# Will this change to a Trainium2 kernel pass its check?

The kernel runs 3 model parts in a row (gemma, jetmoe, whisper) on the 8 cores of one Trainium2 chip. It is written with Tile and Bass and kept as a source tree under src/, which a build step joins into one file. The check builds it, runs it in the instruction-level simulator with the race detector on, and compares the outputs with a reference. The source before the change passes.

## The change

~~~diff
--- a/src/gemma/body.py
+++ b/src/gemma/body.py
@@ -57,15 +57,16 @@
     play(k, order, STAGES, steps)
 def projection_and_norm(k):
     order = """
-        share:0:y a3 o1 a3* o1* load_up warm:4:4 residual:0 share:1:y o2 input:0 share:0:x o2* share:2:y residual:1 o3
-        input:1 share:1:x o3* share:3:y warm:4:4 residual:2
+        share:0:y a3 o1 a3* o1* load_up share:1:y warm:4:6 residual:0 o2 input:0 share:0:x o2* residual:1 o3 share:2:y
+        input:1 share:1:x o3*
     """
     play(k, order, STAGES, k.steps)
 def first_units(k):
     k.hidden_tiles()
     steps = tokens(k, s=mlp_scale) | {f"u{t}": gate_up(k, 0, t, t) for t in range(NT)}
     order = """
-        u0 input:2 share:2:x u0 residual:3 u0 s0 input:3 share:3:x load_second u1 s0* u0* u1 s1 u1 s1* u1* u2 u2 u2 s2
+        u0 share:3:y residual:2 u0 input:2 share:2:x residual:3 u0 s0 input:3 share:3:x load_second u1 s0* u0* u1 s1 u1
+        s1* u1* u2 u2 u2 s2
     """
     play(k, order, STAGES, steps)
     load_gate_up(k, 2, None)
~~~

## Review

The diff moves share:3:y and residual:2 from the first order string in src/gemma/body.py to the second, reorders other share, residual and input steps within the strings, turns one warm:4:4 into warm:4:6 and drops the other. This look reads the whole of that region of the file: which functions do share, residual, input and o2* name, and what do play and STAGES do with the order?

~~~text
$ cat -n src/gemma/body.py | sed -n '1,80p'
1	from src.common.exchange import open_exchange
2	from src.common.hw import ACT, DVE, P
3	from src.common.order import play, run
4	from src.common.products import keep_warm
5	from src.common.vectors import one_plus
6	from src.gemma.attention import attend
7	from src.gemma.config import KD, NT
8	from src.gemma.down import down, finish, make_gain, send_x1
9	from src.gemma.loads import (
10	    load_attention, load_down, load_first_up, load_gate_up, load_owned_gain,
11	)
12	from src.gemma.mlp import gate_up, gate_up_pipeline
13	from src.gemma.oproj import make_gains, mlp_input, mlp_scale, output_projection, residual, share
14	from src.gemma.qkv import (
15	    input_scale, input_stats, load_tables, make_mask, project_k, project_q, project_v, rotary_tables, rotate_k,
16	    transpose_x,
17	)
18	def x_on_dve(k, t):
19	    transpose_x(k, t, range(3), DVE)
20	def x_on_both(k, t):
21	    transpose_x(k, t, (0, 1), DVE)
22	    transpose_x(k, t, (2,), ACT)
23	def load_up(k):
24	    load_first_up(k, k.projected)
25	def load_second_group(k):
26	    load_gate_up(k, 1, k.last_x1T)
27	STAGES = dict(
28	    warm=keep_warm, x=x_on_dve, xx=x_on_both, stats=input_stats, scale=input_scale, rotate=rotate_k,
29	    gains=make_gains, load_up=load_up, share=share, residual=residual, input=mlp_input,
30	    load_second=load_second_group,
31	)
32	def tokens(k, **stages):
33	    return {f"{name}{t}": stage(k, t) for name, stage in stages.items() for t in range(NT)}
34	def prologue(k):
35	    received = [*k.k_raw, *k.v, *k.mixT, k.rows, *k.shares, *k.h_main, *k.h_rest]
36	    k.ex = open_exchange(k, received, 24, 6, "a")
37	    load_attention(k)
38	    k.program.rank(DVE)
39	    k.c.make_ones()
40	    load_tables(k)
41	    k.program.rank(ACT)
42	    k.c.make_zeros()
43	    keep_warm(k, 9, 7)
44	    k.c.make_identity()
45	    make_mask(k)
46	    k.ga = one_plus(k, "mid", "ga", k.ga_raw[:], [P, KD])
47	    k.c.make_identity32()
48	    play(k, "x:0 stats:0 warm:4:4 xx:1 stats:1 scale:0", STAGES)
49	def attention(k):
50	    k.steps = steps = tokens(k, q=project_q, a=attend, o=output_projection)
51	    for u in range(2):
52	        steps |= {f"k{u}": project_k(k, u), f"v{u}": project_v(k, u), f"rot{u}": rotary_tables(k, u)}
53	    order = """
54	        k0* v0* xx:2 xx:3 stats:2 stats:3 rot0 k1* rot0* rotate:0 scale:1 v1* rot1
55	        q0* rot1* q1 a0 q1* a0 q2 a1 a0* rotate:1 q2* a1 q3 q3 gains a1* a2 q3* o0 a2 a3 o0* a2*
56	    """
57	    play(k, order, STAGES, steps)
58	def projection_and_norm(k):
59	    order = """
60	        share:0:y a3 o1 a3* o1* load_up warm:4:4 residual:0 share:1:y o2 input:0 share:0:x o2* share:2:y residual:1 o3
61	        input:1 share:1:x o3* share:3:y warm:4:4 residual:2
62	    """
63	    play(k, order, STAGES, k.steps)
64	def first_units(k):
65	    k.hidden_tiles()
66	    steps = tokens(k, s=mlp_scale) | {f"u{t}": gate_up(k, 0, t, t) for t in range(NT)}
67	    order = """
68	        u0 input:2 share:2:x u0 residual:3 u0 s0 input:3 share:3:x load_second u1 s0* u0* u1 s1 u1 s1* u1* u2 u2 u2 s2
69	    """
70	    play(k, order, STAGES, steps)
71	    load_gate_up(k, 2, None)
72	    load_down(k)
73	    load_owned_gain(k)
74	    play(k, "u3 s2* u2* u3 s3 u3 s3* u3*", STAGES, steps)
75	    k.ex.settle()
76	    k.free("w0", "mix")
77	def other_units(k, between):
78	    for n in range(NT, 3 * NT):
79	        g, t = divmod(n, NT)
80	        gate_up_pipeline(k, g, t, n)
~~~

Against lines 58-70, which are the source before the change, the diff moves share:1:y ahead of warm, and share:3:y with residual:2 behind hidden_tiles and the first u0 step; play itself lies in src/common/order.py by line 3. Line 13 takes share, residual, mlp_input and mlp_scale from src/gemma/oproj.py. Which tiles, banks and semaphores do these stages read and write?

~~~text
$ cat -n src/gemma/oproj.py | sed -n '1,80p'
1	import concourse.bass as bass
2	from src.common.hw import ALU, BF16, DVE, P
3	from src.common.norms import rsqrt_of_parts, rsqrt_of_rows, share_row, square_sum
4	from src.common.products import accumulate, combine, scaled_sum, take_blocks, take_scaled, transpose_all
5	from src.common.vectors import TokenRow, feature_blocks, one_plus, spread
6	from src.gemma.config import COLS, EPS, ROOT_D
7	def make_gains(k):
8	    k.g_a2 = one_plus(k, "mid", "g_a2", spread(k, k.g2_raw[:], "gain_a")[:], [P, COLS])
9	    k.gm = one_plus(k, "mid", "gm", k.gm_raw[:], [P, 2])
10	    k.gr = one_plus(k, "mid", "gr", k.gr_raw[:], [16, 2])
11	def mine(k, t, n):
12	    at = 6 + "yx".index(n)
13	    return k.r[t][:, at : at + 1]
14	def share(k, t, n):
15	    if n == "x":
16	        k.ex.gather(k.shares[t][:], mine(k, t, n))
17	        return
18	    at = 32 * t
19	    k.last_row = share_row(k, mine(k, t, n), k.row[at : at + 1, :], k.rows[at : at + 8, :], k.ex)
20	def mean_share(k, values, total):
21	    square_sum(k.nc, values, total, k.junk[:, 0 : values.shape[1]], ROOT_D)
22	def output_projection(k, t):
23	    y = k.psum("y", [P, COLS], turn=t)
24	    pairs = [(k.mixT[t][:, i // 2, i % 2, :], k.wo[:, i, :]) for i in range(16)]
25	    accumulate(k.nc, y[:], pairs[:8], stop=False)
26	    yield
27	    k.projected = accumulate(k.nc, y[:], pairs[8:], start=False)
28	    mean_share(k, y[:], mine(k, t, "y"))
29	    combine(k.nc, k.yg[t][:], y[:], k.g_a2[:], ALU.mult)
30	def scale(k, t, n):
31	    if n == "y":
32	        return rsqrt_of_rows(k, "sum_y", k.rows, slice(32 * t, 32 * t + 8), k.r[t][:, 0:2], EPS)
33	    r = k.r[t][:, 2:3]
34	    rsqrt_of_parts(k.nc, r, k.shares[t][:, :, 0], EPS, k.added[t][:], k.c.minus_half[:])
35	    return r
36	def residual(k, t):
37	    r = scale(k, t, "y")
38	    scaled_sum(k.nc, k.x1[:, t, :], k.yg[t][:], r, k.x[t][:, bass.ds(k.program.rank(DVE) * COLS, COLS)])
39	    mean_share(k, k.x1[:, t, :], mine(k, t, "x"))
40	def mlp_input(k, t):
41	    nc, ident = k.nc, k.c.ident[:]
42	    main, rest = feature_blocks(k.x1[:, t, 0:256], 2), feature_blocks(k.x1[:, t, 256:288], 2)
43	    ps = k.psum("x1T", [P, 4, P], BF16)
44	    transpose_all(nc, ident, [(ps[:, j, :], main[:, j, :]) for j in range(2)])
45	    transpose_all(nc, ident, [(ps[0:16, 2 + j, :], rest[:, j, :]) for j in range(2)])
46	    a, b = k.x1T[t]
47	    take_blocks(nc, DVE, a, ps[:, 0:2, :], k.gm)
48	    k.ex.everyone(k.h_main[t][:].rearrange("p (R j) q -> p R j q", j=2), a[:], "R p j q -> S p R j q")
49	    for j in range(2):
50	        k.last_x1T = take_scaled(nc, DVE, b[:, j, :], ps[0:16, 2 + j, :], k.gr[:, j : j + 1])
51	    k.ex.gather_in_turn(k.h_rest[t][:], b[:])
52	def mlp_scale(k, t):
53	    row, r = TokenRow(k, "r2", [k.diag[:, n, :] for n in range(2)]), scale(k, t, "x")
54	    row.diagonal(r)
55	    row.remainder(r)
56	    yield
57	    row.spread()
58	    row.keep(k.r2[:, t, :], DVE)
~~~

Lines 14-39 show share of y calling share_row on k.rows and setting k.last_row, and residual calling rsqrt_of_rows under the name sum_y; line 50 sets k.last_x1T. Candidate hazards: the sum_y PSUM bank, the reuse of k.row, and the exchange semaphore order. Line 3 points to src/common/norms.py: how do share_row and rsqrt_of_rows allocate, signal and wait?

~~~text
$ cat -n src/common/norms.py | sed -n '1,70p'
1	from src.common.hw import ACT, AF, ALU, AX, P
2	from src.common.products import product, take
3	def square_sum(nc, values, total, junk, root=None):
4	    how = {} if root is None else dict(scale=root)
5	    return nc.scalar.activation(out=junk, in_=values, func=AF.Square, accum_out=total, **how)
6	def power(nc, out, values, minus_half):
7	    nc.gpsimd.tensor_tensor(out=out, in0=values, in1=minus_half, op=ALU.pow)
8	def rsqrt_of_parts(nc, out, parts, eps, scratch, minus_half):
9	    n = parts.shape[1]
10	    nc.vector.tensor_scalar(
11	        out=scratch[:, 1 : n + 1], in0=parts, scalar1=1.0, scalar2=eps, op0=ALU.mult, op1=ALU.add,
12	        accum_out=scratch[:, 0:1],
13	    )
14	    power(nc, out, scratch[:, 0:1], minus_half)
15	def share_row(k, column, row, rows, exchange):
16	    ps = k.psum("row", [1, P])
17	    product(k.nc, ps[:], column, k.c.ident32[:])
18	    written = take(k.nc, ACT, row, ps[:])
19	    exchange.gather_rows(rows, row)
20	    return written
21	def rsqrt_of_rows(k, use, rows, eight, out, eps):
22	    ps = k.psum(use, [P, 1])
23	    product(k.nc, ps[:], rows[eight, :], k.c.ones32[eight, 0:1])
24	    k.nc.vector.tensor_scalar_add(out[:, 0:1], ps[:], eps)
25	    power(k.nc, out[:, 1:2], out[:, 0:1], k.c.minus_half[:])
26	    return out[:, 1:2]
27	def rsqrt_by_root(nc, out, squares, width, eps, scratch):
28	    nc.scalar.activation(out=scratch, in_=squares, func=AF.Sqrt, scale=1.0 / width, bias=eps)
29	    nc.vector.reciprocal(out, scratch)
30	def rsqrt_by_exp(nc, out, variance, **eps):
31	    nc.scalar.activation(out=out, in_=variance, func=AF.Ln, scale=1.0, **eps)
32	    nc.scalar.activation(out=out, in_=out, func=AF.Exp, scale=-0.5)
33	def mean_and_variance(nc, values, out, stats, cuts):
34	    for n, (lo, hi) in enumerate(zip(cuts, cuts[1:])):
35	        last = nc.vector.bn_stats(out=stats[:, n, :], in_=values[:, lo:hi])
36	    nc.vector.bn_aggr(out=out, in_=stats)
37	    return last
38	def center_and_scale(nc, out, values, mean, rstd, parts=2):
39	    width = values.shape[1] // parts
40	    for lo in range(0, width * parts, width):
41	        nc.vector.tensor_scalar(
42	            out=out[:, lo : lo + width], in0=values[:, lo : lo + width], scalar1=mean, scalar2=rstd,
43	            op0=ALU.subtract, op1=ALU.mult,
44	        )
45	def sum_of_parts(nc, out, parts):
46	    nc.vector.tensor_reduce(out=out, in_=parts.rearrange("t r c -> t c r"), axis=AX, op=ALU.add)
47	def variance_of_sums(nc, minus_mean, mean_square, mean, variance, eps):
48	    nc.vector.tensor_scalar(out=mean, in0=minus_mean, scalar1=-1.0, scalar2=None, op0=ALU.mult)
49	    nc.vector.scalar_tensor_tensor(
50	        out=variance, in0=minus_mean, scalar=mean, in1=mean_square, op0=ALU.mult, op1=ALU.add
51	    )
52	    nc.vector.tensor_scalar(out=variance, in0=variance, scalar1=0.0, scalar2=eps, op0=ALU.max, op1=ALU.add)
~~~

Line 19 of src/gemma/oproj.py sets k.last_row and line 50 sets k.last_x1T, both dependent on the order of the moved stages; the diff moves the last share of y. Who reads last_row, last_x1T, sum_y, and where are row, rows, yg, hidden_tiles and the mid and PSUM banks placed?

~~~text
$ grep -rnE 'last_row|last_x1T|sum_y|hidden_tiles|k\.rows?\b|"rows?"|"yg|"x1T"|"gate|yg\b|"mix"|"w0"' src
src/jetmoe/body.py:56:    with section(k.tc, "gate") as done:
src/jetmoe/layer.py:29:        self.free("gates")
src/jetmoe/layer.py:54:        names = ("started", "tile3", "blocks", "gated", "upped", "filled", "summed", "taken", "sent", "spent")
src/jetmoe/layer.py:55:        super().__init__(k.sems, *names, **dict.fromkeys(("full", "cut", "turned", "rows"), N_GROUPS))
src/jetmoe/overflow.py:58:        gates=tile("gates", [P, E]), mine=tile("mine", [P, E], F32),
src/jetmoe/overflow.py:68:    dma(out=s["gates"][:], in_=k.ins["gates"][bass.ds(t0, P), :])
src/jetmoe/overflow.py:69:    combine(nc, s["mine"][:], s["gates"][:], k.is_mine[:], ALU.mult)
src/jetmoe/loads.py:8:    gates, rank = k.ins["gates"], k.program.rank(ACT)
src/jetmoe/loads.py:9:    k.gates, k.gates_own = k.tile("gates", "gates", [P, TB, E]), k.tile("gates", "gates_own", [OWN, E])
src/jetmoe/loads.py:10:    k.gT16 = k.tile("gates", "gT16", [P, ND])
src/whisper/self_attn.py:76:        mo = k.psum("mix", [P, 2, T])
src/whisper/self_attn.py:83:        mc = k.psum("mix", [32, T])
src/schedule.py:35:        gemma.free("late", "rows", "sums", "pair", "got", "parts", "x1_own")
src/gemma/down.py:37:        ps, how = k.psum("sum_y2", [P, 1])[:], {}
src/gemma/body.py:26:    load_gate_up(k, 1, k.last_x1T)
src/gemma/body.py:35:    received = [*k.k_raw, *k.v, *k.mixT, k.rows, *k.shares, *k.h_main, *k.h_rest]
src/gemma/body.py:65:    k.hidden_tiles()
src/gemma/body.py:76:    k.free("w0", "mix")
src/gemma/layer.py:25:        self.g_m2_raw = tile("rows", "g_m2_raw", [P, COLS])
src/gemma/layer.py:33:            self.keep_columns(name, 0, tile("w0", f"{name}0", [P, 16, GROUP]))
src/gemma/layer.py:39:        self.mixT = [tile("mix", f"mixT{t}", [P, N_CORES, 2, P]) for t in range(NT)]
src/gemma/layer.py:63:        self.yg = [tile("w2", f"yg{t}", [P, COLS], F32) for t in range(NT)]
src/gemma/layer.py:70:        self.row, self.rows = tile("mid", "row", [P, P], F32), tile("mid", "rows", [P, P], F32)
src/gemma/layer.py:78:        gate = tile("mid", "gate", [P, 3, P], F32)
src/gemma/layer.py:80:            {"gate": gate, "gelu": tile("mid", f"gelu{i}", [P, 3, P]), "up": tile("mid", f"up{i}", [P, 3, P])}
src/gemma/layer.py:83:    def hidden_tiles(self):
src/gemma/layer.py:94:        self.rows_out = [tile("rows", f"row_out{t}", [P, COLS]) for t in range(NT)]
src/gemma/layer.py:95:        token = tile("rows", "token", [P, OWN], F32)
src/gemma/layer.py:99:        self.same = tile("rows", "same", [P, N_CORES, OWN], F32)
src/gemma/mlp.py:5:NAMES = ("gate", "up")
src/gemma/mlp.py:14:        lambda: combine(nc, b["gate"][:], ps["gate"][:], r2, ALU.mult),
src/gemma/mlp.py:15:        lambda: nc.scalar.activation(out=b["gelu"][:], in_=b["gate"][:], func=AF.Gelu_apprx_tanh),
src/gemma/mlp.py:33:    with section(k.tc, f"gate_up{n}") as done:
src/gemma/mlp.py:35:        done(dve, 1, ps["gate"])
src/gemma/mlp.py:37:        done(act, 1, b["gate"])
src/gemma/plan.py:28:    gain_a=3, row=5, y=(2, 3), sum_y=0, x1T=0, r2=6,
src/gemma/plan.py:31:    y2=(0, 1, 2, 3, 4, 5), sum_y2=7,
src/gemma/attention.py:28:    mix = k.psum("mix", [P, 2, P])
src/gemma/oproj.py:19:    k.last_row = share_row(k, mine(k, t, n), k.row[at : at + 1, :], k.rows[at : at + 8, :], k.ex)
src/gemma/oproj.py:29:    combine(k.nc, k.yg[t][:], y[:], k.g_a2[:], ALU.mult)
(45 lines in all)
~~~

The sum_y, row and x1T uses map to PSUM banks at src/gemma/plan.py:28; sum_y and x1T both have bank 0. Line 63 of src/gemma/layer.py puts the yg tiles in region w2. Since residual reads yg and residual:2 now follows hidden_tiles, does hidden_tiles at line 83 free or reuse any region with yg, x1 or row?

~~~text
$ cat -n src/gemma/layer.py | sed -n '20,99p'
20	        self.wq = tile("w_in", "wq", [P, KD, HD])
21	        self.wk = tile("w_in", "wk", [P, KD, P])
22	        self.wv = tile("w_in", "wv", [P, KD, P])
23	        self.wo = tile("wo", "wo", [P, 16, COLS])
24	        self.g2_raw = tile("w1", "g2_raw", [1, COLS])
25	        self.g_m2_raw = tile("rows", "g_m2_raw", [P, COLS])
26	        self.gm_raw = tile("mid", "gm_raw", [P, 2])
27	        self.gr_raw = tile("mid", "gr_raw", [16, 2])
28	        self.w_rest = {
29	            name: [tile("wr", f"{name}_rest{n}", [P, 2, width]) for n, width in enumerate((GROUP, FC - GROUP))]
30	            for name in ("w_gate", "w_up")
31	        }
32	        for name in ("w_gate", "w_up"):
33	            self.keep_columns(name, 0, tile("w0", f"{name}0", [P, 16, GROUP]))
34	    def keep_columns(self, name, g, w):
35	        self.w_all[name, g], self.w_main[name, g] = w, [w[:, :, P * j : P * j + P] for j in range(3)]
36	    def attention_tiles(self):
37	        tile = self.tile
38	        self.xT = [tile("xT", f"xT{u}", [P, KD, 256]) for u in range(2)]
39	        self.mixT = [tile("mix", f"mixT{t}", [P, N_CORES, 2, P]) for t in range(NT)]
40	        self.h_main = [tile("h2", f"h_main{t}", [P, 16, P]) for t in range(NT)]
41	        self.h_rest = [tile("h2", f"h_rest{t}", [P, 2, P]) for t in range(NT)]
42	        self.cs = tile("w1", "cs", [P, 3, T])
43	        self.rot = tile("w1", "rot", [P, 2, NT, P])
44	        self.k_mine = [tile("w2", f"k_mine{u}", [P, 256]) for u in range(2)]
45	        self.v_mine = [tile("w2", f"v_mine{u}", [P, 2, P]) for u in range(2)]
46	        self.k_raw = [tile("w1", f"k_raw{u}", [P, 2, 256]) for u in range(2)]
47	        self.kT = [tile("w1", f"kT{u}", [P, 2, 256]) for u in range(2)]
48	        self.v = [tile("w1", f"v{u}", [P, 2, 2, P]) for u in range(2)]
49	        self.tmp_k = [tile("w1", f"tmp_k{i}", [P, 2, 256]) for i in range(2)]
50	        self.tmp_q = [tile("w1", f"tmp_q{i}", [P, 2, P]) for i in range(2)]
51	        self.q_raw = [tile("w1", f"q_raw{i}", [P, 2, P]) for i in range(2)]
52	        self.qT = [tile("w2", f"qT{t}", [P, 2, P]) for t in range(NT)]
53	        self.mix = [tile("w2", f"mix{t}", [P, 2, P]) for t in range(NT)]
54	        self.att = [
55	            {
56	                "th": tile("w2", f"th{i}", [P, 384], F32),
57	                "p": tile("w2", f"p{i}", [P, 384]),
58	                "pT": tile("w2", f"pT{i}", [P, 3, P]),
59	                "st": tile("mid", f"st{i}", [P, 8], F32),
60	            }
61	            for i in range(2)
62	        ]
63	        self.yg = [tile("w2", f"yg{t}", [P, COLS], F32) for t in range(NT)]
64	        self.junk = tile("late", "junk", [P, COLS])
65	        self.junk_x = tile("w2", "junk_x", [P, D])
66	        for name in ("sx", "sx_eps", "ra"):
67	            setattr(self, name, tile("mid", name, [P, NT], F32))
68	    def mlp_tiles(self):
69	        tile = self.tile
70	        self.row, self.rows = tile("mid", "row", [P, P], F32), tile("mid", "rows", [P, P], F32)
71	        self.shares = [tile("mid", f"shares{t}", [P, N_CORES, 1], F32) for t in range(NT)]
72	        self.added = [tile("mid", f"added{t}", [P, N_CORES + 1], F32) for t in range(NT)]
73	        self.r = [tile("late", f"r{t}", [P, 9], F32) for t in range(NT)]
74	        self.x1 = tile("late", "x1", [P, NT, COLS])
75	        self.x1T = [(tile("mid", f"x1T{t}", [P, 2, P]), tile("mid", f"x1r{t}", [16, 2, P])) for t in range(NT)]
76	        self.r2 = tile("mid", "r2", [P, NT, P], F32)
77	        self.diag = tile("mid", "diag", [P, 2, P])
78	        gate = tile("mid", "gate", [P, 3, P], F32)
79	        self.gu = [
80	            {"gate": gate, "gelu": tile("mid", f"gelu{i}", [P, 3, P]), "up": tile("mid", f"up{i}", [P, 3, P])}
81	            for i in range(2)
82	        ]
83	    def hidden_tiles(self):
84	        self.free("wo")
85	        self.hid = {(t, g): self.tile("hid", f"hid{t}{g}", [P, 3, P]) for t in range(NT) for g in range(NG)}
86	    def output_tiles(self):
87	        self.free("h2", "w2", "wr", "mid")
88	        tile = self.tile
89	        self.x1_own = tile("x1_own", "x1_own", [P, NT, COLS])
90	        self.got = [tile("got", f"got{t}", [P, N_CORES, COLS]) for t in range(NT)]
91	        self.parts = [tile("parts", f"part{i}", [P, D]) for i in range(2)]
92	        self.y2, self.pair = tile("sums", "y2", [P, COLS], F32), tile("pair", "pair", [P, 2, COLS], F32)
93	        self.next = [tile("next", f"next{t}", [P, D]) for t in range(NT)]
94	        self.rows_out = [tile("rows", f"row_out{t}", [P, COLS]) for t in range(NT)]
95	        token = tile("rows", "token", [P, OWN], F32)
96	        self.nc.vector.tensor_reduce(
97	            out=token[:], in_=self.c.ident32[:].rearrange("p (c i) -> p i c", i=OWN), axis=AX, op=ALU.add
98	        )
99	        self.same = tile("rows", "same", [P, N_CORES, OWN], F32)
~~~

Lines 83-87 of src/gemma/layer.py show hidden_tiles freeing wo alone, with yg in w2; k.x was not in those lines. What are the full bank and SBUF region plans, including the gate and up banks of u0 against bank 5 of row and bank 0 of sum_y and x1T?

~~~text
$ cat -n src/gemma/plan.py | sed -n '1,60p'
1	from src.common.arena import SLOT, area
2	REGIONS = dict(
3	    late=area("A", 0, 4416),
4	    rows=area("B"),
5	    mid=area("C"),
6	    x=area("D0"),
7	    xT=area("D1"),
8	    w_in=area("D2"),
9	    mix=area("D3"),
10	    wo=area("E"),
11	    h2=area("F"),
12	    wr=area("G"),
13	    w0=area("H0"),
14	    w1=area("H1"),
15	    w2=area("H2"),
16	    w_down=area("D0 D1 D2", 0, 41472),
17	    x1_own=area("D2", 15872, 2304),
18	    hid=area("E"),
19	    sums=area("C", 2 * SLOT, 1152),
20	    pair=area("H2", 0, 2304),
21	    got=area("F"),
22	    parts=area("G"),
23	    own=area("D0", 0, 4608),
24	    next=area("H2", 4736, 18432),
25	)
26	BANKS = dict(
27	    xT=(0, 1, 6), rot=7, k=2, v=3, q=(4, 5), scores=6, pT=1, mix=7,
28	    gain_a=3, row=5, y=(2, 3), sum_y=0, x1T=0, r2=6,
29	    gate=(4, 2), up=(5, 3),
30	    gate_pipe=(0, 2, 4), up_pipe=(1, 3, 5),
31	    y2=(0, 1, 2, 3, 4, 5), sum_y2=7,
32	)
~~~

Lines 26-32 of src/gemma/plan.py give bank 5 to row, (4, 2) to gate and (5, 3) to up, while sum_y and x1T share bank 0; hid shares area E with wo, and w2 and x are separate areas. The moved share:3:y takes row inside u0. In src/gemma/mlp.py, at which step does gate_up allocate the gate and up tiles, write them and read them last?

~~~text
$ cat -n src/gemma/mlp.py | sed -n '1,60p'
1	from src.common.hw import AF, ALU, P
2	from src.common.products import accumulate, combine
3	from src.common.sync import in_turn, section
4	from src.gemma.config import KD
5	NAMES = ("gate", "up")
6	def pairs(k, name, g, t, j):
7	    w, rest, f = k.w_main[f"w_{name}", g][j], k.w_rest[f"w_{name}"][g > 0], P * (3 * max(g - 1, 0) + j)
8	    main = [(w[:, kk, :], k.h_main[t][:, kk, :]) for kk in range(16)]
9	    return main + [(rest[:, kk, f : f + P], k.h_rest[t][:, kk, :]) for kk in range(KD - 16)]
10	def evacuation(k, ps, g, t, n):
11	    nc, b, h = k.nc, k.gu[n % 2], k.hid[t, g]
12	    r2 = k.r2[:, t : t + 1, :].to_broadcast([P, 3, P])
13	    return (
14	        lambda: combine(nc, b["gate"][:], ps["gate"][:], r2, ALU.mult),
15	        lambda: nc.scalar.activation(out=b["gelu"][:], in_=b["gate"][:], func=AF.Gelu_apprx_tanh),
16	        lambda: combine(nc, b["up"][:], ps["up"][:], r2, ALU.mult),
17	        lambda: combine(nc, h[:], b["gelu"][:], b["up"][:], ALU.mult),
18	    )
19	def gate_up(k, g, t, n):
20	    ps = {name: k.psum(name, [P, 3, P], turn=n) for name in NAMES}
21	    for j in range(3):
22	        for name in NAMES:
23	            accumulate(k.nc, ps[name][:, j, :], pairs(k, name, g, t, j))
24	        yield
25	    for step in evacuation(k, ps, g, t, n):
26	        step()
27	def gate_up_pipeline(k, g, t, n):
28	    nc = k.nc
29	    ps = {name: k.psum(name + "_pipe", [P, 3, P], turn=n) for name in NAMES}
30	    b, h = k.gu[n % 2], k.hid[t, g]
31	    pe, dve, act = k.sems.engines("pe", "dve", "act")
32	    scale_gate, gelu, scale_up, multiply = evacuation(k, ps, g, t, n)
33	    with section(k.tc, f"gate_up{n}") as done:
34	        done(pe, 2, *(k.w_all[f"w_{name}", g] for name in NAMES), *(rest[1] for rest in k.w_rest.values()), k.h_main[t], k.h_rest[t])
35	        done(dve, 1, ps["gate"])
36	        done(dve, 2, ps["up"], k.r2)
37	        done(act, 1, b["gate"])
38	        done(dve, 3, b["gelu"], b["up"], h)
39	        for name in NAMES:
40	            for j in range(3):
41	                last = accumulate(nc, ps[name][:, j, :], pairs(k, name, g, t, j))
42	            last.then_inc(pe, 1)
43	        in_turn(pe, [(nc.vector, scale_gate, dve)])
44	        in_turn(dve, [(nc.scalar, gelu, act)])
45	        in_turn(pe, [(nc.vector, scale_up, dve)], first=1)
46	        nc.vector.wait_ge(act, 1)
47	        in_turn(dve, [(nc.vector, multiply, dve)], first=1)
~~~

Lines 19-26 of src/gemma/mlp.py show gate and up allocated before the first yield and read last in evacuation after the third; with turn 0 up is in bank 5 while share:3:y allocates row there. Whether that closes, waits or overlaps depends on psum and on play. Where are psum, play, run, and the pools of banks defined?

~~~text
$ grep -rnE 'def psum|def (play|run|free|tile)\b|BANKS|tile_pool|space="PSUM"|\.release\(|bank' src
src/jetmoe/dispatch.py:17:def half_bank(k, h):
src/jetmoe/dispatch.py:18:    return k.bank[(0, 7)[h]][:].bitcast(BF16).rearrange("p (j t) -> p j t", j=ND // 2)
src/jetmoe/dispatch.py:21:    transpose_all(k.nc, k.c.ident[:], [(half_bank(k, j // 8)[:, j % 8, :], x[:, j, :]) for j in range(ND)])
src/jetmoe/dispatch.py:25:        take_blocks(k.nc, which, k.xT[:, js, ts(b, P)], half_bank(k, h), k.gT[:, js], wide=which == DVE)
src/jetmoe/dispatch.py:27:    return Sums(k.bank[1:], spans(ND + 2, PER_BANK), CAP, STRIDE)
src/jetmoe/down.py:6:from src.jetmoe.plan import CUT_BANKS, DOWN_BANKS, TURN_BANKS
src/jetmoe/down.py:9:    return Sums(k.bank, DOWN_BANKS, CAP, STRIDE)
src/jetmoe/down.py:31:    if which not in CUT_BANKS[g]:
src/jetmoe/down.py:33:    b, sums = CUT_BANKS[g][which], down_sums(k)
src/jetmoe/down.py:34:    at, n = DOWN_BANKS[b]
src/jetmoe/down.py:43:    nc.tensor.wait_ge(p.cut[g], len(CUT_BANKS[g]))
src/jetmoe/down.py:44:    if g and TURN_BANKS[g] == TURN_BANKS[g - 1]:
src/jetmoe/down.py:46:    for u, b in enumerate(TURN_BANKS[g]):
src/jetmoe/down.py:47:        tb = k.bank[b][:].bitcast(BF16)
src/jetmoe/down.py:56:    src, dst = k.bank[TURN_BANKS[g][u]][:].bitcast(BF16)[:, 0 : n * P], k.y_send[i][:, u, at : at + n * P]
src/jetmoe/body.py:2:from src.common.hw import ACT, AF, DVE, N_BANKS, N_CORES, P
src/jetmoe/body.py:63:        used = [k.hsT, k.hs_last, k.sg_last, k.rstd, k.c.ident, k.sg, k.hT, k.gT, k.slot_rstd, *k.bank]
src/jetmoe/body.py:69:        done(p.started, 1, k.hT, *k.bank, *k.ring.read())
src/jetmoe/body.py:76:        done(p.summed, TB, k.hid, k.c.zeros, *k.bank, *k.ring.read())
src/jetmoe/body.py:77:        done(p.upped, N_BANKS, k.sg, k.hT)
src/jetmoe/body.py:82:        done(p.rows[N_GROUPS - 1], 2, k.yw, k.c.ident, k.hid, *k.bank)
src/jetmoe/layer.py:1:from src.common.hw import BF16, F32, N_BANKS, N_CORES, P
src/jetmoe/layer.py:9:from src.jetmoe.plan import BANKS, REGIONS
src/jetmoe/layer.py:12:        super().__init__(program, "jetmoe", out, REGIONS, BANKS)
src/jetmoe/layer.py:23:        self.bank = self.map.hold(range(N_BANKS), [P, 512])
src/jetmoe/overflow.py:51:    def tile(name, shape, dtype=BF16, region="dense"):
src/jetmoe/overflow.py:77:        tb = k.bank[j % 2][:].bitcast(BF16)[:, 0:P]
src/jetmoe/overflow.py:86:        ps = k.bank[2 * m + 2][:, 0:P]
src/jetmoe/overflow.py:96:    ps = k.bank[6][:, 0:CHUNK]
src/jetmoe/overflow.py:110:        ps = k.bank[c][0:OWN, :]
src/jetmoe/shared.py:1:from src.common.hw import ACT, AF, ALU, BF16, N_BANKS, N_CORES, P, ts
src/jetmoe/shared.py:4:def shared_bank(k, b):
src/jetmoe/shared.py:5:    return k.bank[(0, 7)[b % 2]]
src/jetmoe/shared.py:7:    out = shared_bank(k, b)[:, 0 : 2 * FSL].rearrange("p (n f) -> p n f", n=2)
src/jetmoe/shared.py:10:    nc, bank = k.nc, shared_bank(k, b)
src/jetmoe/shared.py:15:    act = nc.scalar.activation(sg[:], bank[:, 0:FSL], AF.Silu, scale=rs)
src/jetmoe/shared.py:20:        hs[:].rearrange("p (j i) -> p j i", j=FSJ), by_block(bank[:, FSL : 2 * FSL]), rs, by_block(sg[:]),
src/jetmoe/shared.py:26:    return k.bank[6][:].bitcast(BF16)[:, 2 * (STRIDE + 2) : 2 * (STRIDE + 2) + 2 * P]
src/jetmoe/shared.py:51:    return k.bank[N_BANKS - 1][:, 512 - DSL : 512]
src/jetmoe/plan.py:37:BANKS = dict(route=6, weigh=7)
(123 lines in all)
~~~

The result was cut at 40 of 123 lines and did not show the definitions of psum, play or run; it did show REGIONS and BANKS passed to the base class, and self.map.hold called, in src/jetmoe/layer.py. Narrowed to src/common: where are psum, turn and the bank tiles allocated, and what releases them?

~~~text
$ grep -rnE 'def (psum|play|run|hold|bank|take|open|free|close|drop)\b|self\.psum|\bpsum\b|tile_pool|alloc_|\brelease|\bturn\b' src/common
src/common/sync.py:9:            self.held[name] = self.tc.alloc_semaphore(name)
src/common/products.py:14:def take(nc, which, dst, src):
src/common/products.py:43:def turned(k, use, srcs, turn=0):
src/common/products.py:45:    ps = k.psum(use, [cols, len(srcs), rows], BF16, turn)
src/common/products.py:48:def turn_into(k, dst, use, srcs, which=DVE, turn=0):
src/common/products.py:49:    return take(k.nc, which, dst, turned(k, use, srcs, turn)[:])
src/common/products.py:51:    ps = into if into is not None else k.psum(bank, [P, 2 * ZEROS])
src/common/arena.py:32:    def __init__(self, sbuf, psum):
src/common/arena.py:33:        self.sbuf, self.psum = sbuf, psum
src/common/arena.py:42:    def release(self, owner):
src/common/arena.py:44:    def bank(self, bank, shape, dtype, name):
src/common/arena.py:49:        return self.psum.tile(list(shape), dtype, name=f"{name}_{self.banks}", offset=bank * BANK)
src/common/arena.py:60:    def free(self, *regions):
src/common/arena.py:63:            self.arena.release((self.layer, region))
src/common/arena.py:64:    def close(self):
src/common/arena.py:67:    def hold(self, banks, shape, dtype=F32):
src/common/arena.py:74:    def bank(self, use, shape, dtype=F32, turn=0):
src/common/arena.py:76:        bank = banks if isinstance(banks, int) else banks[turn % len(banks)]
src/common/stream.py:17:        self.turn = 0
src/common/stream.py:23:                    slot, self.turn = self.turn, (self.turn + 1) % SLOTS
src/common/order.py:1:def run(steps, count=None):
src/common/order.py:9:def play(k, order, stages, steps=(), background=None):
src/common/vectors.py:12:    ps = k.psum(use, [n, *rows.shape[1:]])
src/common/vectors.py:21:    ps = k.psum(use, [P, step, n])
src/common/vectors.py:45:        self.ps = self.k.psum(self.use, [P, self.n])
src/common/exchange.py:92:    def release(self, tile):
src/common/program.py:7:    def __init__(self, tc, ins, outs, sbuf, psum):
src/common/program.py:9:        self.arena, self.sems, self.exchanges = Arena(sbuf, psum), Semaphores(tc), 0
src/common/program.py:25:    def psum(self, use, shape, dtype=F32, turn=0):
src/common/program.py:26:        return self.map.bank(use, shape, dtype, turn)
src/common/program.py:27:    def free(self, *regions):
src/common/norms.py:16:    ps = k.psum("row", [1, P])
src/common/norms.py:22:    ps = k.psum(use, [P, 1])
src/common/topology.py:38:    regs = {name: nc.alloc_register(engine=which, name="core_" + name) for name in values}
~~~

The grep points to src/common/arena.py: bank() at line 44 makes a named psum tile at offset bank times BANK, and the map's bank at line 74 picks banks by turn. Does arena.py close or release a previous bank tile before the next one, and is the psum a stack where the scheduler waits on old tiles?

~~~text
$ cat -n src/common/arena.py | sed -n '1,80p'
1	from math import prod
2	from src.common.hw import BANK, BF16, BYTES, F32
3	SBUF_BYTES = 212832
4	GRAIN = 32
5	SLOT = 8192
6	AREAS = dict(
7	    constants=2080,
8	    A=4576,
9	    B=3840,
10	    C=17984,
11	    D0=18432,
12	    D1=18432,
13	    D2=18432,
14	    D3=18432,
15	    E=9216,
16	    F=18432,
17	    G=9216,
18	    H0=24576,
19	    H1=24576,
20	    H2=24576,
21	)
22	def area(names, at=0, size=None):
23	    order, names = list(AREAS), names.split()
24	    first = order.index(names[0])
25	    assert order[first : first + len(names)] == names, names
26	    whole = sum(AREAS[name] for name in names)
27	    size = whole - at if size is None else size
28	    assert at + size <= whole, (names, at, size)
29	    return sum(AREAS[name] for name in order[:first]) + at, size
30	assert sum(AREAS.values()) <= SBUF_BYTES
31	class Arena:
32	    def __init__(self, sbuf, psum):
33	        self.sbuf, self.psum = sbuf, psum
34	        self.live = []
35	        self.held = {}
36	        self.banks = 0
37	    def place(self, owner, lo, hi, name, shape, dtype):
38	        for a, b, other, tile in self.live:
39	            assert hi <= a or b <= lo, f"{owner} {name} [{lo}, {hi}) would land on {other} {tile} [{a}, {b})"
40	        self.live.append((lo, hi, owner, name))
41	        return self.sbuf.tile(list(shape), dtype, name=f"{owner[0]}_{name}", offset=lo)
42	    def release(self, owner):
43	        self.live = [one for one in self.live if one[2] != owner]
44	    def bank(self, bank, shape, dtype, name):
45	        n = -(-prod(shape[1:]) * BYTES[dtype] // BANK)
46	        taken = self.held.keys() & set(range(bank, bank + n))
47	        assert not taken, f"{name} on banks {taken}, which {self.held} hold"
48	        self.banks += 1
49	        return self.psum.tile(list(shape), dtype, name=f"{name}_{self.banks}", offset=bank * BANK)
50	class Map:
51	    def __init__(self, arena, layer, regions, banks=()):
52	        self.arena, self.layer, self.regions, self.banks = arena, layer, regions, dict(banks)
53	        self.used = dict.fromkeys(regions, 0)
54	    def tile(self, region, name, shape, dtype=BF16):
55	        (base, size), at = self.regions[region], self.used[region]
56	        n = (prod(shape[1:]) * BYTES[dtype] + GRAIN - 1) // GRAIN * GRAIN
57	        assert at + n <= size, f"{self.layer} {region} is full at {name}: {at} + {n} > {size}"
58	        self.used[region] = at + n
59	        return self.arena.place((self.layer, region), base + at, base + at + n, name, shape, dtype)
60	    def free(self, *regions):
61	        for region in regions:
62	            self.used[region] = 0
63	            self.arena.release((self.layer, region))
64	    def close(self):
65	        self.free(*self.regions)
66	        self.let_go()
67	    def hold(self, banks, shape, dtype=F32):
68	        tiles = [self.arena.bank(bank, shape, dtype, f"{self.layer}_held") for bank in banks]
69	        self.arena.held |= dict.fromkeys(banks, self.layer)
70	        return tiles
71	    def let_go(self, *banks):
72	        for bank in banks or [bank for bank, layer in self.arena.held.items() if layer == self.layer]:
73	            del self.arena.held[bank]
74	    def bank(self, use, shape, dtype=F32, turn=0):
75	        banks = self.banks[use] if isinstance(use, str) else use
76	        bank = banks if isinstance(banks, int) else banks[turn % len(banks)]
77	        return self.arena.bank(bank, shape, dtype, f"{self.layer}_{use if isinstance(use, str) else 'bank'}")
~~~

Lines 44-49 of src/common/arena.py create each PSUM tile at a fixed offset with no Python release; held banks are checked, ordinary tiles are not. So row of share:3:y lies over the up tile of u0 at bank 5. What do the libraries' docs say happens to an earlier tile at an overlapping offset that is still used later?

~~~text
$ grep -rnE '(offset|overlap|same (bytes|memory|slot)).*(wait|releas|old|earlier|last|later|deadlock)|deadlock.*(tile|slot|releas)|released tile|tile release' docs
(library or docs, not printed)
~~~

The docs result pointed to docs/trainium-docs/programming-models/02-tile.md line 48: hand-placed tiles may overlap, and a tile's first write waits on earlier written tiles; the rest of that line, with the conditions, was cut. Does the page say until when it waits, and what becomes of an earlier tile that is accessed again after the later tile's first write, as u0's up tile would be?

~~~text
$ cat -n docs/trainium-docs/programming-models/02-tile.md | sed -n '40,60p'
(library or docs, not printed)
~~~

The page does answer: the first write of an overlapping tile waits for the last use of tiles written earlier there. That makes row of share:3:y wait for u0's up tile in bank 5, whose last use comes later, in u0's evacuation. The order code of play and the exchange's counters were not read. Does the check stop on this cycle of waits?

## Verdict

1. The change moves share:3:y and residual:2 from before u0 to after its first step (src/gemma/body.py:58-69), and share:1:y and share:2:y within the earlier order.
2. Line 20 of src/gemma/mlp.py takes gate and up before the first yield. With n=0, src/gemma/plan.py:29 gives gate bank 4 and up bank 5. The matmuls for j=1 follow the first yield and those for j=2 the second; the up tile is read last in evacuation (line 16), at u0*.
3. share:3:y calls share_row (src/common/norms.py:16-17), whose row tile is bank 5 (plan.py:28) and is written by a product. Before the change every share of y stood ahead of u0, so row was finished before up; share of x takes no PSUM (oproj.py:15-17).
4. src/common/arena.py:44-49 places tiles at fixed offsets, and its assertion concerns held banks alone. The Tile page, line 48, makes row's first write wait for the last use of up. That use needs u0's later matmuls, likely queued on the same engine behind the row product: a cycle.
5. residual:2 and input:2 use bank 0, apart from 4 and 5. hidden_tiles frees wo alone (layer.py:84); yg is in w2.
6. Open, not read: play, the exchange's semaphore counts for the reordered gathers, the placement of k.x. Bank 5 weighs most and ends in deadlock.

Forecast: deadlock.

## The check

~~~text
tile_stack_gemma_jetmoe_whisper_b.py: 50 modules, 3151 lines
E   concourse.bass_interp.DeadlockException: Deadlock detected!
E   Tile gemma_row_52_2174 (needed by I-2175, InstMatmult from src/common/products.py:6) is waiting for a slot of tag 'offset=10240 bytes=2048 bufs=1 align_bytes=32' of pool 'psum' (bufs=1); all of that tag's slots are held by gemma_up_51_2137.
E   If the tiles on a line above must be live at the same time, raise bufs= for their tag or give some of them another tag.
E   If tiles on the same bytes must be live at the same time, give one of them other bytes, for example with offset= or a larger ring window.
Core 0 deadlocked waiting for tile slot gemma_row_52_2174 (space=PSUM, bytes=262144, tag=Some("offset=10240 bytes=2048 bufs=1 align_bytes=32_psum_98")) in I-2175
(cores stuck: [0]; every core's waits and its program are in check.log)
1 failed
~~~

## Finding the cause

The check answered yes: gemma_row waits for the slot of gemma_up at offset 10240, which is bank 5. A cure may move row to another bank, so every tile live at a share of y matters. The grep in src/common showed play in src/common/order.py. How does play advance the steps, and what does keep_warm's bank choice rest on?

~~~text
$ cat -n src/common/order.py | sed -n '1,40p'
1	def run(steps, count=None):
2	    while count is None or count > 0:
3	        try:
4	            next(steps)
5	        except StopIteration:
6	            return
7	        if count is not None:
8	            count -= 1
9	def play(k, order, stages, steps=(), background=None):
10	    for word in order.split():
11	        name, *args = word.rstrip("*-").split(":")
12	        if name in steps:
13	            run(steps[name], None if word.endswith("*") else 1)
14	        elif background is not None and name in background.units:
15	            background.unit(name, load=not word.endswith("-"))
16	        else:
17	            stages[name](k, *(int(arg) if arg.isdigit() else arg for arg in args))
18	class Background:
19	    def __init__(self, stream, units, reads):
20	        self.stream, self.units, self.reads = stream, units, reads
21	        self.evacuate, self.pending, self.last = None, None, None
22	        self.loads, self.rate = [], 1
23	    def unit(self, name, load=True):
24	        assert self.pending not in self.reads(name), (self.pending, name)
25	        last, evacuate = self.units.pop(name)()
26	        self.settle()
27	        self.evacuate, self.pending, self.last = evacuate, name, last or self.last
28	        if self.loads and load:
29	            self.stream.behind(self.loads[: self.rate], self.last)
30	            del self.loads[: self.rate]
31	    def settle(self):
32	        if self.evacuate:
33	            self.evacuate()
34	        self.evacuate, self.pending = None, None
~~~

Lines 9-17 of order.py show that a word found in steps runs one step without a star and to the end with one, while a stage word calls its whole function, so up stays live from the first u0 to u0*. keep_warm was not in those lines; the grep in src/common put a psum(bank) call at line 51 of products.py. Which bank does keep_warm take and which engine evacuates it?

~~~text
$ cat -n src/common/products.py | sed -n '1,60p'
1	from src.common.constants import ZEROS
2	from src.common.hw import ACT, AF, ALU, BF16, DVE, P, engine
3	def accumulate(nc, out, pairs, start=True, stop=True, **how):
4	    pairs = list(pairs)
5	    for n, (lhsT, rhs) in enumerate(pairs):
6	        last = nc.tensor.matmul(out, lhsT, rhs, start=start and n == 0, stop=stop and n == len(pairs) - 1, **how)
7	    return last
8	def product(nc, out, lhsT, rhs, **how):
9	    return accumulate(nc, out, [(lhsT, rhs)], **how)
10	def transpose_all(nc, ident, moves):
11	    for dst, src in moves:
12	        last = nc.tensor.transpose(dst, src, ident)
13	    return last
14	def take(nc, which, dst, src):
15	    if which == ACT:
16	        return nc.scalar.copy(out=dst, in_=src)
17	    return engine(nc, which).tensor_copy(dst, src)
18	def take_scaled(nc, which, dst, src, scale):
19	    if which == ACT:
20	        return nc.scalar.mul(dst, src, scale)
21	    return engine(nc, which).tensor_scalar_mul(dst, src, scale)
22	def take_shifted(nc, which, dst, src, bias, scale=None):
23	    if which == ACT:
24	        scale = 1.0 if scale is None else scale
25	        return nc.scalar.activation(out=dst, in_=src, func=AF.Identity, bias=bias, scale=scale)
26	    if scale is None:
27	        return nc.vector.tensor_scalar(out=dst, in0=src, scalar1=bias, scalar2=None, op0=ALU.add)
28	    return nc.vector.tensor_scalar(out=dst, in0=src, scalar1=scale, scalar2=bias, op0=ALU.mult, op1=ALU.add)
29	def take_blocks(nc, which, dst, src, gain, bias=None, wide=False):
30	    if wide:
31	        columns = gain.rearrange("p (j t) -> p j t", t=1).to_broadcast(list(src.shape))
32	        combine(nc, dst, src, columns, ALU.mult)
33	        return
34	    for j in range(src.shape[1]):
35	        if bias is None:
36	            take_scaled(nc, which, dst[:, j, :], src[:, j, :], gain[:, j : j + 1])
37	        else:
38	            take_shifted(nc, which, dst[:, j, :], src[:, j, :], bias[:, j : j + 1], gain[:, j : j + 1])
39	def combine(nc, dst, a, b, op):
40	    return nc.vector.tensor_tensor(out=dst, in0=a, in1=b, op=op)
41	def scaled_sum(nc, dst, a, scale, b, op=ALU.add, **more):
42	    return nc.vector.scalar_tensor_tensor(out=dst, in0=a, scalar=scale, in1=b, op0=ALU.mult, op1=op, **more)
43	def turned(k, use, srcs, turn=0):
44	    rows, cols = srcs[0].shape
45	    ps = k.psum(use, [cols, len(srcs), rows], BF16, turn)
46	    transpose_all(k.nc, k.c.ident[0:rows, 0:rows], [(ps[:, j, :], src) for j, src in enumerate(srcs)])
47	    return ps
48	def turn_into(k, dst, use, srcs, which=DVE, turn=0):
49	    return take(k.nc, which, dst, turned(k, use, srcs, turn)[:])
50	def keep_warm(k, n, bank=None, into=None):
51	    ps = into if into is not None else k.psum(bank, [P, 2 * ZEROS])
52	    out = ps[:, 0 : 2 * ZEROS].rearrange("p (a n) -> p a n", a=2)
53	    for _ in range(n):
54	        k.nc.tensor.matmul(out, k.c.zeros[:, 0:P], k.c.zero_columns(2 * ZEROS), start=True, stop=True)
~~~

Line 51 of products.py shows that keep_warm takes the bank named in the order, so warm:4:6 lies in bank 6. share:0:y runs between steps of a3, so the bank that replaces 5 for row must not be held by a3. Which PSUM tiles does attend in src/gemma/attention.py keep across its yields?

~~~text
$ cat -n src/gemma/attention.py | sed -n '1,60p'
1	from src.common.hw import ACT, AF, P
2	from src.common.products import accumulate, take, turn_into
3	from src.common.softmax import divide, exponentials, masked_row_max
4	from src.gemma.config import CAP, SCORE
5	def attend(k, t):
6	    nc = k.nc
7	    first = max(t - 2, 0)
8	    keys = list(range(first, t + 1))
9	    n = P * len(keys)
10	    s = k.psum("scores", [P, n])
11	    for u in sorted({j // 2 for j in keys}):
12	        mine = [j for j in keys if j // 2 == u]
13	        lo, hi = mine[0], mine[-1] + 1
14	        cols = slice(P * (lo % 2), P * (lo % 2) + P * (hi - lo))
15	        out = s[:, P * (lo - first) : P * (hi - first)]
16	        accumulate(nc, out, [(k.qT[t][:, h, :], k.kT[u][:, h, cols]) for h in range(2)])
17	    b = k.att[t % 2]
18	    th, p, st = b["th"][:, 0:n], b["p"][:, 0:n], b["st"]
19	    nc.scalar.activation(out=th, in_=s[:], func=AF.Tanh, scale=SCORE)
20	    mask = k.mask[:, 3 - len(keys) :, :].rearrange("p a b -> p (a b)")
21	    masked_row_max(nc, th, mask, st, CAP)
22	    exponentials(nc, p, th, st, -1.0)
23	    divide(nc, p, st)
24	    yield
25	    pT = b["pT"][:, 0 : len(keys), :]
26	    turn_into(k, pT, "pT", [p[:, P * i : P * i + P] for i in range(len(keys))])
27	    yield
28	    mix = k.psum("mix", [P, 2, P])
29	    for h in range(2):
30	        accumulate(nc, mix[:, h, :], [(k.v[j // 2][:, h, j % 2, :], pT[:, i, :]) for i, j in enumerate(keys)])
31	    take(nc, ACT, k.mix[t][:], mix[:])
32	    k.ex.gather(k.mixT[t][:], k.mix[t][:])
~~~

Lines 10-32 of attention.py show scores and pT read before the yield that follows them, and mix, in bank 7, taken and copied out after the last yield, so a3 keeps no bank between steps. An open point is the exchange that share:3:y and residual:2 now meet in a new order. How does src/common/exchange.py count and order gather_rows, gather, everyone and gather_in_turn?

~~~text
$ cat -n src/common/exchange.py | sed -n '1,80p'
1	from concourse.kernels.custom_comms import collective
2	from src.common.hw import ALL, ALU, N_CORES, POOL
3	from src.common.topology import arms, increments_to_root
4	RING = 34
5	def open_exchange(k, outs, sends, lanes, stream, patient=True):
6	    program = k.program
7	    n = sends + lanes if program.exchanges else RING
8	    assert sends + lanes <= RING
9	    program.exchanges += 1
10	    block = k.tc.collective(replica_groups=ALL, shared_outs=[o[:] for o in outs], sems=n, stream=stream)
11	    return Exchange(k.tc, block, n - sends - lanes, sends, patient)
12	class Exchange:
13	    def __init__(self, tc, block, spare, sends, patient):
14	        self.tc, self.block, self.patient = tc, block, patient
15	        self.cc = block.__enter__()
16	        slots = list(self.cc.sems)[spare:]
17	        self.arrivals, self.lanes = slots[:sends], slots[sends:]
18	        self.unread = []
19	    def _begin(self, tracked):
20	        lane = None
21	        if tracked:
22	            lane = self.lanes.pop(0)
23	            self.lanes.append(lane)
24	            while self.patient and any(u[0] is lane for u in self.unread):
25	                self._settle_oldest()
26	        return self.arrivals.pop(0), lane
27	    def _sent(self, lane=None, count=0, srcs=()):
28	        if lane is not None:
29	            self.unread.append((lane, count, list(srcs)))
30	        if self.block is not None:
31	            self.block.__exit__(None, None, None)
32	            self.block = None
33	    def meet(self, *outs):
34	        self.cc.wait_entry_barrier(synchronizes=[o[:] for o in outs])
35	        self._sent()
36	    def everyone(self, dst, src, repeat=None, tracked=True, later=False, **pattern):
37	        arrived, lane = self._begin(tracked)
38	        if repeat is not None:
39	            pattern["repeat"] = repeat
40	        inc = self.cc.remote_dma_broadcast_einops(dst, src, remote_sem=arrived, local_sem=lane, **pattern)
41	        self._sent(lane, self.tc.nc.gpsimd.remote_dma_broadcast_local_sem_inc, [src])
42	        if later:
43	            return arrived, inc, dst
44	        self.arrive((arrived, inc, dst))
45	    def gather(self, dst, src):
46	        self.everyone(dst, src, _pattern("R p -> S p R", src))
47	    def gather_rows(self, dst, src):
48	        self.everyone(dst, src, _pattern("R p -> S (R p)", src))
49	    def gather_in_turn(self, dst, src):
50	        self.everyone(dst, src, _pattern("R i -> S (i R)", src))
51	    def scatter(self, dst, src, **how):
52	        return self.everyone(dst, src, rearrange=_pattern("R (S i) -> S i R", src), **how)
53	    def scatter_rows(self, dst, src, **how):
54	        sizes = dict(i=src.shape[0] // N_CORES)
55	        return self.everyone(dst, src, rearrange=_pattern("R (S i) -> S (R i)", src), sizes=sizes, **how)
56	    def scatter_blocks(self, dst, src, **how):
57	        i, blocks = src.shape[0] // N_CORES, src.rearrange("p (c f) -> p c f", c=N_CORES)
58	        return self.everyone(dst, blocks, rearrange="R (S i) c f -> S (c i) R f", sizes=dict(i=i), **how)
59	    def arrive(self, arrival):
60	        slot, inc, dst = arrival
61	        self.cc.wait_inc(slot, inc, acquire=[dst])
62	    def pair(self, moves):
63	        arrived, lane = self._begin(True)
64	        share = 16 // len(moves(0))
65	        for core in arms(self.tc, [POOL]):
66	            self.cc.remote_dma_fused(
67	                [
68	                    core.transfer(core.rank ^ flip, range(n * share, (n + 1) * share), pieces, arrived)
69	                    for n, (flip, pieces) in enumerate(moves(core.rank % 2))
70	                ],
71	                local_sem=lane,
72	            )
73	        every = [piece for parity in range(2) for _, pieces in moves(parity) for piece in pieces]
74	        self._sent(lane, 16, [src for _, src in every])
75	        self.cc.wait_inc(arrived, 16, acquire=[dst for dst, _ in every])
76	    def to_root(self, parts):
77	        arrivals = [self._begin(False)[0] for _ in parts]
78	        for core in arms(self.tc, [POOL]):
79	            for arrived, (slot, src, landing) in zip(arrivals, parts):
80	                if core.rank:
~~~

The first 80 lines of src/common/exchange.py are printed above. The release at line 92 and settle lie further down. How do the remaining lines hold and free the semaphores, and do any of them depend on the order of sends?

~~~text
$ cat -n src/common/exchange.py | sed -n '81,150p'
81	                    how = dict(dma_engine_mask=core.engines_to(0), **core.target(0))
82	                    self.cc.remote_dma(slot(core.rank), src, remote_sem=arrived, local_sem=None, **how)
83	                else:
84	                    self.cc.wait_inc(arrived, increments_to_root(), acquire=landing)
85	        self._sent()
86	    def _settle_oldest(self):
87	        lane = self.unread[0][0]
88	        mine = [u for u in self.unread if u[0] is lane]
89	        self.unread = [u for u in self.unread if u[0] is not lane]
90	        srcs = [src for u in mine for src in u[2]]
91	        self.cc.wait_inc(lane, sum(u[1] for u in mine), acquire_for_writing=srcs, block_collective=True)
92	    def release(self, tile):
93	        while any(src.tensor.name == tile[:].tensor.name for u in self.unread for src in u[2]):
94	            self._settle_oldest()
95	    def settle(self):
96	        while self.unread:
97	            self._settle_oldest()
98	    @property
99	    def last_trigger(self):
100	        return self.cc.last_trigger
101	def _pattern(rows, src):
102	    free = " ".join("abc"[: len(src.shape) - 1])
103	    return f"{rows.replace(' ->', f' {free} ->')} {free}"
104	def sum_over_cores(tc, part, total):
105	    collective(tc, "AllReduce", ALU.add, ALL, ins=[part[:, :]], outs=[total[:, :]])
106	def gather_over_cores(tc, part, whole):
107	    collective(tc, "AllGather", ALU.bypass, ALL, ins=[part[:, :]], outs=[whole[:, :]])
108	def hand_over(exchange, x, rows, cols=slice(None)):
109	    assert rows.shape[0] * N_CORES == x.shape[0]
110	    exchange.gather_rows(x[:, cols], rows)
111	def hand_over_blocks(exchange, x, rows):
112	    i, blocks = x.shape[0] // N_CORES, x.rearrange("p (c f) -> p c f", f=rows.shape[1])
113	    exchange.everyone(blocks, rows, "R (c i) f -> S (R i) c f", sizes=dict(i=i))
~~~

Lines 19-48 and 59-61 of exchange.py give each send of a share an arrival slot of its own and a wait that acquires its destination, so the order of the shares reuses no arrival. Bank 7 is the candidate for row. Which places call share_row, read last_row, or take the uses rot, mix, sum_y2 and warm, whose live time could meet row in bank 7?

~~~text
$ grep -rnE 'share_row|last_row|psum\("(row|rot|mix|sum_y2|r2)"|"rot"|TokenRow\(|turn_into\(k|warm:' src/gemma
src/gemma/down.py:37:        ps, how = k.psum("sum_y2", [P, 1])[:], {}
src/gemma/body.py:48:    play(k, "x:0 stats:0 warm:4:4 xx:1 stats:1 scale:0", STAGES)
src/gemma/body.py:60:        share:0:y a3 o1 a3* o1* load_up share:1:y warm:4:6 residual:0 o2 input:0 share:0:x o2* residual:1 o3 share:2:y
src/gemma/layer.py:43:        self.rot = tile("w1", "rot", [P, 2, NT, P])
src/gemma/attention.py:26:    turn_into(k, pT, "pT", [p[:, P * i : P * i + P] for i in range(len(keys))])
src/gemma/attention.py:28:    mix = k.psum("mix", [P, 2, P])
src/gemma/qkv.py:26:    ps = turned(k, "rot", [k.rot[:, i, 2 * u + t, :] for i in range(2) for t in range(2)])
src/gemma/oproj.py:3:from src.common.norms import rsqrt_of_parts, rsqrt_of_rows, share_row, square_sum
src/gemma/oproj.py:19:    k.last_row = share_row(k, mine(k, t, n), k.row[at : at + 1, :], k.rows[at : at + 8, :], k.ex)
src/gemma/oproj.py:53:    row, r = TokenRow(k, "r2", [k.diag[:, n, :] for n in range(2)]), scale(k, t, "x")
~~~

The tile named in the check's message, gemma_row_52, and the hold of gemma_up_51 are to be confirmed. Does check.log name further tiles or instructions that wait in the same cycle?

~~~text
$ grep -rnE 'gemma_row|gemma_up|gemma_gate|waiting for|stuck' check.log
2:Core 0, ins I-2176, InstTensorCopy from src/common/products.py:16 deadlocked waiting for instruction I-2175, InstMatmult from src/common/products.py:6 to complete in instruction I-2176
3:Core 0, ins I-2178, InstRemoteDMABroadcastHostgenTriggerAnt from src/common/exchange.py:40 deadlocked waiting for instruction I-2176, InstTensorCopy from src/common/products.py:16 to complete in instruction I-2178
4:Core 0, ins I-2179, InstRemoteWaitInc from src/common/exchange.py:61 deadlocked waiting for instruction I-2178, InstRemoteDMABroadcastHostgenTriggerAnt from src/common/exchange.py:40 to complete in instruction I-2179
5:Core 0, ins I-2181, InstMatmult from src/common/products.py:6 deadlocked waiting for instruction I-2175, InstMatmult from src/common/products.py:6 to start in instruction I-2181
6:Core 0, ins I-2182, InstTensorScalarPtr from src/common/norms.py:24 deadlocked waiting for instruction I-2181, InstMatmult from src/common/products.py:6 to complete in instruction I-2182
7:Core 0, ins I-2183, InstTensorTensor from src/common/norms.py:7 deadlocked waiting for instruction I-2182, InstTensorScalarPtr from src/common/norms.py:24 to complete in instruction I-2183
8:Core 0, ins I-2183, InstTensorTensor from src/common/norms.py:7 deadlocked waiting for instruction I-2179, InstRemoteWaitInc from src/common/exchange.py:61 to start in instruction I-2183
9:Core 0, ins I-2184, InstTensorScalarPtr from src/common/products.py:42 deadlocked waiting for instruction I-2183, InstTensorTensor from src/common/norms.py:7 to complete in instruction I-2184
10:Core 0, ins I-2184, InstTensorScalarPtr from src/common/products.py:42 deadlocked waiting for instruction I-2182, InstTensorScalarPtr from src/common/norms.py:24 to start in instruction I-2184
11:Core 0, ins I-2185, InstActivation from src/common/norms.py:5 deadlocked waiting for instruction I-2184, InstTensorScalarPtr from src/common/products.py:42 to complete in instruction I-2185
12:Core 0, ins I-2185, InstActivation from src/common/norms.py:5 deadlocked waiting for instruction I-2176, InstTensorCopy from src/common/products.py:16 to start in instruction I-2185
13:Core 0, ins I-2186, InstMatmult from src/common/products.py:6 deadlocked waiting for instruction I-2181, InstMatmult from src/common/products.py:6 to start in instruction I-2186
14:Core 0, ins I-2187, InstMatmult from src/common/products.py:6 deadlocked waiting for instruction I-2186, InstMatmult from src/common/products.py:6 to start in instruction I-2187
15:Core 0, ins I-2188, InstMatmult from src/common/products.py:6 deadlocked waiting for instruction I-2187, InstMatmult from src/common/products.py:6 to start in instruction I-2188
16:Core 0, ins I-2189, InstMatmult from src/common/products.py:6 deadlocked waiting for instruction I-2188, InstMatmult from src/common/products.py:6 to start in instruction I-2189
[cut]
~~~

The grep in src/gemma showed the uses rot, mix and sum_y2, which plan.py puts in bank 7, and the call of share_row in oproj.py; check.log lines 2-16 show the copy, the send, the arrival wait and later matmuls all hanging on I-2175, the row product. Does moving row from bank 5 to bank 7 end that cycle and pass the check?

The build stops because gemma_row_52, needed by matmul I-2175, waits for the slot at offset 10240, bank 5, which gemma_up_51 holds. gate_up (src/gemma/mlp.py:20) takes up with n=0, so bank 5 by plan.py:29, and reads it last in evacuation at u0*. The first u0 step yields after j=0. The changed line 68 of src/gemma/body.py then runs share:3:y, whose share_row (norms.py:16-17) takes row, also bank 5 by plan.py:28. The row product waits for the last use of up; that use needs the matmuls of j=1 and j=2, and check.log line 5 shows matmul I-2181 waiting for I-2175 to start, with the matmuls of lines 13-16 waiting in a chain behind I-2181. The move of share:3:y into u0 set this off.

~~~diff
--- a/src/gemma/plan.py
+++ b/src/gemma/plan.py
@@ -25,7 +25,7 @@
 )
 BANKS = dict(
     xT=(0, 1, 6), rot=7, k=2, v=3, q=(4, 5), scores=6, pT=1, mix=7,
-    gain_a=3, row=5, y=(2, 3), sum_y=0, x1T=0, r2=6,
+    gain_a=3, row=7, y=(2, 3), sum_y=0, x1T=0, r2=6,
     gate=(4, 2), up=(5, 3),
     gate_pipe=(0, 2, 4), up_pipe=(1, 3, 5),
     y2=(0, 1, 2, 3, 4, 5), sum_y2=7,
~~~

The kernel likely builds and passes. In plan.py, bank 7 serves rot, mix and sum_y2 besides row; mix is copied out within one step of attend, and rot and sum_y2 likely fall before and after the shares of y, so row meets none of them open there.

~~~text
tile_stack_gemma_jetmoe_whisper_b.py: 50 modules, 3151 lines
Relative error of output 0 in the simulator: 8.000e-03
Relative error of output 1 in the simulator: 9.049e-03
Relative error of output 2 in the simulator: 1.021e-02
1 passed
~~~

## Why

In the changed src/gemma/body.py, share:3:y runs after the first step of u0. By then gate_up has taken up in PSUM bank 5 (src/gemma/mlp.py:20, src/gemma/plan.py:29); its matmuls for j=1 and j=2 and the evacuation that reads it come later. share_row also takes row in bank 5 (plan.py:28). At the build, Tile's scheduler stopped: gemma_row_52, needed by matmul I-2175, waited for the slot held by gemma_up_51, while later matmuls waited, directly or through one another, for I-2175 to start. With the order kept and only row moved to bank 7, the check passed.

In these runs, row on up's bank deadlocked when share:3:y came between u0's first matmuls and its evacuation; the check passed with every share of y ahead of u0, and in the changed order with row on bank 7.

Read before the verdict: src/gemma/body.py:1-80, src/gemma/oproj.py:1-80, src/common/norms.py:1-70, src/gemma/layer.py:20-99, src/gemma/plan.py:1-60, src/gemma/mlp.py:1-60, src/common/arena.py:1-80, docs/trainium-docs/programming-models/02-tile.md:40-60.
